# Will this change to a Trainium2 kernel pass its check?

The kernel runs 4 model parts in a row (eva02, gmlpl, whispd, pythia410) on the 8 cores of one Trainium2 chip. It is written with Tile and Bass and kept as a source tree under src/, which a build step joins into one file. The check builds it, runs it in the instruction-level simulator with the race detector on, and compares the outputs with a reference. The source before the change passes.

## The change

~~~diff
--- a/src/common/warm.py
+++ b/src/common/warm.py
@@ -16,14 +16,16 @@
     s.keep(s.primed, k.prime, k.ones)
 class Fill:
     def __init__(self, env):
-        self.env, self.left, self.held = env, [], []
+        self.env, self.first, self.left, self.held = env, [], [], []
     def add(self, work, needs=False):
         self.left.append((work, needs))
+    def urge(self, work):
+        self.first.append((work, False))
     def put(self, s, n=1, banks=(BANK,), hold=False):
-        found = bool(self.left)
-        for i in range(min(n, len(self.left))):
+        found = bool(self.first or self.left)
+        for i in range(min(n, len(self.first) + len(self.left))):
             bank = banks[i % len(banks)]
-            work, needs = self.left.pop(0)
+            work, needs = (self.first or self.left).pop(0)
             self.settle(s, None if needs else bank)
             wait(self.env.nc.tensor, *(s.used.values() if needs else [s.used.get(bank)]))
             body = work(s, bank)
--- a/src/eva02/attention.py
+++ b/src/eva02/attention.py
@@ -6,12 +6,12 @@
 from src.eva02 import config as c
 HALF = c.TOKENS // 2
 class Pipeline:
-    def __init__(self, env, p, k, wave, warmers=0):
-        self.env, self.nc, self.p, self.k, self.w = env, env.nc, p, k, p.w[wave]
+    def __init__(self, env, p, k, warmers=0):
+        self.env, self.nc, self.p, self.k = env, env.nc, p, k
         self.warmers = warmers
-        self.units = [(slot, h) for slot in c.WAVES[wave] for h in range(c.HEADS)]
+        self.units = [(p.w[w], i, h) for w, slots in c.WAVES.items() for i in range(len(slots)) for h in range(c.HEADS)]
         self.n = len(self.units)
-        self.round, self.turn, self.pair_of = 0, 0, []
+        self.round, self.turn, self.pair_of, self.ahead = 0, 0, [], False
     def use(self, s):
         self.s = s
         self.scored, self.top, self.expd, self.normed, self.turned, self.copied, self.valued = ({} for _ in range(7))
@@ -23,16 +23,16 @@
     def give(self, pair, tick):
         self.freed[pair] = tick
     def scores(self, u):
-        slot, h = self.units[u]
+        w, slot, h = self.units[u]
         nc, p, rows = self.nc, self.p, slice(64 * h, 64 * h + 64)
         pair, free = self.take()
         self.pair_of.append(pair)
         ps = self.env.arena.pair(pair, HALF)
         wait(nc.tensor, free)
         for i in range(2):
-            mm = nc.tensor.matmul(ps[:, i, :], lhsT=self.w.q[rows, u // 2 * 128:(u // 2 + 1) * 128], rhs=p.kk[rows, i * HALF:(i + 1) * HALF], start=True, stop=True)
+            mm = nc.tensor.matmul(ps[:, i, :], lhsT=w.q[rows, slot * 128:(slot + 1) * 128], rhs=p.kk[rows, i * HALF:(i + 1) * HALF], start=True, stop=True)
         t = self.scored[u] = self.s.pe(mm)
-        self.s.keep(t, self.w.q, p.kk, self.env.arena.pairs[pair])
+        self.s.keep(t, w.q, p.kk, self.env.arena.pairs[pair])
     def maximum(self, u):
         nc, p, pair = self.nc, self.p, self.pair_of[u]
         wait(nc.vector, self.scored.get(u), self.expd.get(u - 2))
@@ -70,31 +70,44 @@
         self.copied[u] = t
         self.s.keep(t, p.pt[i], self.env.arena.pairs[2])
     def values(self, u):
-        slot, h = self.units[u]
-        nc, p, rows, w = self.nc, self.p, slice(64 * h, 64 * h + 64), self.w
+        w, slot, h = self.units[u]
+        nc, p, rows = self.nc, self.p, slice(64 * h, 64 * h + 64)
         mix = self.env.arena.bank(6, 128)
-        wait(nc.tensor, self.copied.get(u), self.mixed.get(u // 2 - 1))
+        wait(nc.tensor, self.copied.get(u), self.mixed.get(u // 2 - 1), self.s.used.get(6))
         for j in range(c.SLOTS):
             mm = nc.tensor.matmul(mix[rows, :], lhsT=p.v[:, j, rows], rhs=p.pt[u % 2][:, j * 128:(j + 1) * 128], start=j == 0, stop=j == c.SLOTS - 1)
         t = self.valued[u] = self.s.pe(mm)
         self.s.keep(t, p.v, p.pt[u % 2], self.env.arena.pairs[3])
         if h == 1:
-            i = u // 2
             wait(nc.scalar, t)
-            t = self.mixed[i] = self.s.act(nc.scalar.activation(out=w.mixt[:, i * 128:(i + 1) * 128], in_=mix, func=Act.Identity, bias=p.cols("b_v")))
+            t = self.mixed[u // 2] = self.s.act(nc.scalar.activation(out=w.mixt[:, slot * 128:(slot + 1) * 128], in_=mix, func=Act.Identity, bias=p.cols("b_v")))
             self.s.keep(t, w.mixt, p.cols.cols, self.env.arena.pairs[3])
+            for half in range(2):
+                self.env.fill.urge(lambda s, bank, half=half: self.out(s, bank, w, slot, half, u // 2))
+    def out(self, s, bank, w, slot, half, i):
+        nc, p, ps, cols = self.nc, self.p, self.env.arena.bank(bank), slice(half * 512, half * 512 + 512)
+        wait(nc.tensor, self.mixed.get(i) if s is self.s else None)
+        t = s.pe(nc.tensor.matmul(ps, lhsT=w.mixt[:, slot * 128:(slot + 1) * 128], rhs=p.wo[:, cols], start=True, stop=True))
+        yield
+        on_dve = bank % 2 == 0
+        wait(nc.vector if on_dve else nc.scalar, t)
+        u = s.dve(nc.vector.tensor_copy(w.part[:, slot, cols], ps)) if on_dve else s.act(nc.scalar.copy(w.part[:, slot, cols], ps))
+        s.keep(t, w.mixt, p.wo)
+        s.keep(u, w.part)
+        return u
     def run(self, rounds):
         for _ in range(rounds):
-            r, self.round = self.round, self.round + 1
+            r = self.round
             if r == 0:
                 self.scores(0)
                 self.maximum(0)
                 self.exponential(0)
                 self.scores(1)
                 warm(self.env, self.s, self.k, 8)
-            if r + 1 < self.n:
+            if r + 1 < self.n and not self.ahead:
                 self.maximum(r + 1)
                 self.exponential(r + 1)
+            self.round, self.ahead = r + 1, False
             if r + 2 < self.n:
                 self.scores(r + 2)
             self.env.fill.put(self.s) or warm(self.env, self.s, self.k, self.warmers)
@@ -104,23 +117,18 @@
             if 0 <= r - 1 < self.n:
                 self.copy(r - 1)
                 self.values(r - 1)
-    def out(self, i):
-        nc, p, w, s = self.nc, self.p, self.w, self.s
-        pair, free = self.take()
-        ps = self.env.arena.pair(pair)
-        wait(nc.tensor, self.mixed.get(i), free)
-        for h in range(2):
-            mm = nc.tensor.matmul(ps[:, h, :], lhsT=w.mixt[:, i * 128:(i + 1) * 128], rhs=p.wo[:, h * 512:(h + 1) * 512], start=True, stop=True)
-        t = s.pe(mm)
-        wait(nc.vector, t)
-        a = s.dve(nc.vector.tensor_copy(w.part[:, i, 0:512], ps[:, 0, :]))
-        wait(nc.scalar, t)
-        b = s.act(nc.scalar.copy(w.part[:, i, 512:1024], ps[:, 1, :]))
-        self.give(pair, [a, b])
-        s.keep(t, w.mixt, p.wo)
-        s.keep([a, b], w.part, self.env.arena.pairs[pair])
+    def turn_over(self):
+        r, self.round = self.round, self.round + 1
+        self.env.fill.put(self.s)
+        self.copy(r - 1)
+        self.values(r - 1)
+        self.maximum(r + 1)
+        self.scores(r + 2)
+        self.env.fill.put(self.s, 2, (7, 6))
+        self.exponential(r + 1)
+        self.normalize(r)
+        self.transpose(r)
     def finish(self):
         self.run(self.n + 1 - self.round)
-        for i in range(self.w.n):
-            self.out(i)
+        self.env.fill.put(self.s, len(self.env.fill.first), (7, 6, 1, 0))
 
--- a/src/eva02/own.py
+++ b/src/eva02/own.py
@@ -3,7 +3,6 @@
 from src.common.norm import row_apply, row_stats
 from src.common.own import add_rows, seed_rows, sum_rows
 from src.common.section import wait
-from src.common.warm import warm
 from src.eva02 import config as c
 def high(x):
     return x[:].bitcast(BF16)[:, 1::2]
@@ -11,15 +10,19 @@
     ps = env.arena.pair(pair, 512, w.own)
     ticks = sum_rows(env, s, k, ps, w.land, w.n, 16, [(k.ones[:, :w.own], p.brow[0]), (k.ident[:w.own, :w.own], w.xo)])
     s.keep(ticks[-1], w.land, w.xo, p.brow[0], k.picks[16][0], k.ident, k.ones)
-    warm(env, s, k, 6 if w.name == "a" else 0)
     return ticks
-def norm_attention(env, s, k, w, pair, ticks):
+def norm_attention(env, s, k, w, pair, ticks, pipe=None):
     nc = env.nc
     ps = env.arena.pair(pair, 512, w.own)
     t = row_stats(env, s, w.ln, [(ps[:, h, :], ticks[h]) for h in range(2)], c.EPS)
+    if pipe:
+        pipe.maximum(pipe.round + 1)
     for h in range(2):
         wait(nc.scalar, w.ln.read[h])
         copied = s.act(nc.scalar.copy(w.x1[:, h * 512:(h + 1) * 512], ps[:, h, :]))
+    if pipe:
+        pipe.exponential(pipe.round + 1)
+        pipe.ahead = True
     done = row_apply(env, s, w.ln, w.xn[:], w.x1[:], [t, copied])
     s.keep(copied, env.arena.pairs[pair])
     s.keep(done, w.xn, w.x1)
--- a/src/eva02/steps.py
+++ b/src/eva02/steps.py
@@ -54,16 +54,18 @@
     if n:
         with Section(env, "pieces") as s:
             env.fill.put(s, n, banks)
-def attend(env, pipe, rounds=None):
+def attend(env, pipe, rounds=None, turn_over=False):
     with Section(env, "eva_attend") as s:
         pipe.use(s)
         pipe.run(rounds) if rounds else pipe.finish()
-def own_rows(env, k, p, wave, pair, idle=0):
-    pair = pair if isinstance(pair, int) else pair.take()[0]
-    with Section(env, f"eva_own_{wave}") as s:
-        warm(env, s, k, idle)
-        ticks = own.sum_attention(env, s, p, k, p.w[wave], pair)
-        own.norm_attention(env, s, k, p.w[wave], pair, ticks)
+        if turn_over:
+            pipe.turn_over()
+def own_rows(env, k, p, pipe):
+    pair = pipe.take()[0]
+    with Section(env, "eva_own_a") as s:
+        ticks = own.sum_attention(env, s, p, k, p.w["a"], pair)
+        own.norm_attention(env, s, k, p.w["a"], pair, ticks, pipe.use(s))
+        env.fill.put(s, 2, (7, 4))
 def own_norm(env, k, p, wave, pair):
     with Section(env, f"eva_own_{wave}") as s:
         own.norm_attention(env, s, k, p.w[wave], pair, [None, None])
@@ -90,9 +92,9 @@
     if w.n - 1 in slots:
         t = shared_stats.turn_out(env, s, k, w.hst, w.st_rows, 6, st, ready)
         s.keep(t, pairs[3])
-def gate(env, k, p, wave, slots):
+def gate(env, k, p, wave, slots, pair_of):
     with Section(env, f"eva_gate_{wave}") as s:
-        gate_slots(env, s, k, p, p.w[wave], slots)
+        gate_slots(env, s, k, p, p.w[wave], slots, pair_of)
 def gate_and_seeds(env, k, p, pair):
     with Section(env, "eva_gate_b") as s:
         gate_slots(env, s, k, p, p.w["b"], [0], extra=lambda: own.seed_ffn(env, s, p, k, p.w["a"], pair, True))
@@ -119,7 +121,8 @@
         if 0 in slots:
             ps_done, mv = shared_stats.collect(env, s, k, w.st_all, w.mv, w.n, 6, c.EPS)
             s.keep(ps_done, pairs[3])
-            warm(env, s, k, 8)
+            env.fill.put(s, 2)
+            warm(env, s, k, 2)
             ready = ffn.norm_hidden(env, s, p, k, w, mv, (4, 5, 6), ps_done)
             s.keep(s.now("act"), p.cols2.cols)
         used = {}
@@ -131,7 +134,7 @@
         done, mv = shared_stats.collect(env, s, k, w.st_all, w.mv, w.n, 6, c.EPS)
         s.keep(done, env.arena.pairs[3])
         s.keep(mv, w.mv)
-        warm(env, s, k, 4)
+        env.fill.put(s, 2)
 def finish(env, k, p, wave, pair, norm, idle=0):
     w = p.w[wave]
     with Section(env, f"eva_out_{wave}") as s:
--- a/src/gmlpl/steps.py
+++ b/src/gmlpl/steps.py
@@ -10,8 +10,8 @@
     with Section(env, "gmlp_ahead") as s:
         t = p.cols.turn(env, k.ident, s)
         s.keep(t, pairs[3], p.cols.cols)
-        done = spatial.turn_positions(env, s, p, k, (4, 5))
-        s.keep(done[-2:], pairs[2])
+        done = spatial.turn_positions(env, s, p, k, (2, 3))
+        s.keep(done[-2:], pairs[1])
 def project_in(env, k, p, wave, idle=0, main=True):
     w, pairs = p.w[wave], env.arena.pairs
     with Section(env, f"gmlp_in_{wave}") as s:
@@ -41,7 +41,7 @@
         ps_done, mv = shared_stats.collect(env, s, k, w.st_all, w.mv, w.n, 6, c.EPS)
         s.keep(ps_done, pairs[3])
         done = between(s)
-        warm(env, s, k, 3)
+        env.fill.put(s, len(env.fill.left) - 9)
         wait(env.nc.tensor, done)
         env.fill.put(s, 3, (7, 3, 2))
         warm(env, s, k, 1)
--- a/src/schedule.py
+++ b/src/schedule.py
@@ -34,7 +34,7 @@
 TO_DRAM = "R (b a) d -> S b (R a) d"
 def program(env, k, stream, e, g, w, q):
     ea, eb, ga, gb = e.w["a"], e.w["b"], g.w["a"], g.w["b"]
-    pa, pb = Pipeline(env, e, k, "a", 2), Pipeline(env, e, k, "b", 2)
+    pipe = Pipeline(env, e, k, 2)
     e.cols2.clear(env)
     w.cols.clear(env)
     eload.first(env, e, stream)
@@ -46,32 +46,31 @@
     eload.third(env, e, stream)
     gload.weights(env, g, stream)
     with meet(env, "a", ea.land[:]) as m:
-        eva.attend(env, pa)
+        eva.attend(env, pipe, 4, turn_over=True)
         m.scatter(ea.part[:], a=16)
     eva.columns(env, k, e.cols2, w.cols)
     k.select(env)
     with meet(env, "a", ea.rows[:]) as m:
-        eva.attend(env, pb, 3)
-        eva.own_rows(env, k, e, "a", pb)
+        eva.attend(env, pipe, 3)
+        eva.own_rows(env, k, e, pipe)
         m.gather(ea.xn[:], SPREAD, a=16)
     wload.attention_weights(env, w, stream, after=ea.x1)
     wload.output_weights(env, w, stream, "o")
     with meet(env, "b", eb.land[:]) as m:
         eva.low(env, e, "a")
-        eva.attend(env, pb)
+        eva.attend(env, pipe)
         m.scatter(eb.part[:], a=16)
     with meet(env, "a", ea.st_all[:]) as m:
         eva.gate_and_sums(env, k, e, 2)
         m.gather(ea.st_rows[:], STATS)
     wload.ffn_weights(env, w, stream, after=ea.ht)
     with meet(env, "b", eb.rows[:]) as m:
-        eva.pieces(env, len(env.fill.left))
         eva.own_norm(env, k, e, "b", 2)
         m.gather(eb.xn[:], SPREAD, a=16)
+    eva.pieces(env, 3, (7, 6, 0))
     with meet(env, "a", ea.land[:]) as m:
-        eva.down(env, k, e, "a", idle=4)
+        eva.down(env, k, e, "a")
         m.scatter(ea.part[:], a=16)
-    wload.output_weights(env, w, stream, "co", after=ea.hidt)
     eva.gate_and_seeds(env, k, e, 1)
     with meet(env, "a", ga.rows[:], env.y0[0:2]) as m:
         eva.finish(env, k, e, "a", 1, OwnNorm(env, ga))
@@ -79,7 +78,7 @@
         m.gather(ea.out[:], TO_DRAM, a=16)
     last = LastSlot(env, e, k, eb, 0)
     with meet(env, "b", eb.st_all[:]) as m:
-        eva.gate(env, k, e, "b", [1])
+        eva.gate(env, k, e, "b", [1], (0, 2))
         eva.gate_last(env, last)
         gmlp.ahead(env, k, g)
         eva.finish_last(env, last)
@@ -89,6 +88,7 @@
         m.gather(ga.st_rows[:], STATS)
     wenter.residual_rows(env, w)
     eva.store(env, ea)
+    wload.output_weights(env, w, stream, "co")
     pload.values(env, q, stream, 0)
     pload.down(env, q, stream, 0)
     gmlp.project_main(env, k, g, "a")
@@ -127,8 +127,8 @@
         whisp.join(env, k, w, enter)
         m.gather(w.xn2[:], whisp.TO_ALL)
         m.gather(gb.st_rows[:], STATS)
+    eva.columns(env, k, q.cols)
     pythia.turn_keys(env, k, q, pcache.CHUNKS[:3])
-    eva.columns(env, k, q.cols)
     pcache.clear(env, q)
     with meet(env, "a", w.land[:, 0, :], w.y[:]) as m:
         whisp.feed_forward(env, k, w)
--- a/src/whispd/steps.py
+++ b/src/whispd/steps.py
@@ -58,7 +58,7 @@
         seed(env, k, ps, c.OWN, p.brow[1], [(mine, p.hi), (mine, p.lo)])
         def beside():
             prime(env, s, k, Act.Gelu_apprx_tanh)
-            env.fill.put(s, 1)
+            env.fill.put(s, 2, (7, 6))
         t = cross_attention.join(env, s, p, beside)
         u = cross_attention.turn_mix(env, s, p, k, 4, t)
         ticks = back(env, s, ps, p.cmixt, p.wco, u)
~~~

## Review

The diff moves wload.output_weights for "co" in src/schedule.py from before gate_and_seeds to after eva.store and drops its argument after=ea.hidt. This look asks where output_weights is defined and where fill.add, fill.put and fill.left stand over the whole of src/.

~~~text
$ grep -rnE 'output_weights|fill\.(add|put|left|held|first)|Fill\(|hidt|\bwco\b|\.settle\(' src
src/gmlpl/steps.py:46:        env.fill.put(s, 3, (7, 3, 2))
src/gmlpl/pieces.py:10:            env.fill.add(lambda s, bank, kt=kt: self.turn(s, bank, kt))
src/gmlpl/pieces.py:12:            env.fill.add(lambda s, bank, i=i: self.gate(s, bank, i), needs=i == 0)
src/gmlpl/pieces.py:14:            env.fill.add(lambda s, bank, m=m: self.main(s, bank, m))
src/gmlpl/pieces.py:68:            fill.add(lambda s, bank, m=m: self.mix(s, bank, m))
src/gmlpl/pieces.py:71:                fill.add(lambda s, bank, i=i, h=h: self.partial(s, bank, i, h), needs=i + h == 0)
src/schedule.py:58:    wload.output_weights(env, w, stream, "o")
src/schedule.py:68:        eva.pieces(env, len(env.fill.left))
src/schedule.py:74:    wload.output_weights(env, w, stream, "co", after=ea.hidt)
src/schedule.py:147:        eva.pieces(env, len(env.fill.left))
src/schedule.py:166:        stream, env.fill = Stream(env), Fill(env)
src/common/warm.py:27:            self.settle(s, None if needs else bank)
src/common/warm.py:33:                self.settle(s, bank)
src/common/section.py:38:            self.env.fill.settle(self)
src/whispd/source.py:8:            fill.add(lambda s, bank, kt=kt: self.turn(s, bank, kt))
src/whispd/source.py:11:                fill.add(lambda s, bank, g=g, h=h: self.keys(s, bank, g, h), needs=g + h == 0)
src/whispd/source.py:13:            fill.add(lambda s, bank, i=i: self.values(s, bank, i))
src/whispd/plan.py:35:        self.wco = t("w_wco", [128, c.KT, c.D])
src/whispd/steps.py:19:        env.fill.put(s, len(env.fill.left), (7, 5))
src/whispd/steps.py:55:        env.fill.put(s, 2, (7, 6))
src/whispd/steps.py:61:            env.fill.put(s, 1)
src/whispd/steps.py:64:        ticks = back(env, s, ps, p.cmixt, p.wco, u)
src/whispd/steps.py:65:        s.keep(ticks[-1], p.cmixt, p.wco, p.brow[1], p.hi, p.lo, k.own[c.OWN], k.ones)
src/whispd/steps.py:67:        env.fill.put(s, len(env.fill.left), (6, 7))
src/whispd/load.py:19:def output_weights(env, p, stream, name, after=None):
src/whispd/load.py:20:    tile = {"o": p.wo, "co": p.wco}[name]
src/whispd/cross_attention.py:18:    env.fill.put(s, 1, hold=True)
src/whispd/cross_attention.py:25:    env.fill.settle(s)
src/pythia410/steps.py:12:        env.fill.put(s, 2) or warm(env, s, k, 8)
src/pythia410/steps.py:15:        env.fill.put(s, 1) or warm(env, s, k, 2)
src/pythia410/attention.py:14:    env.fill.put(s, 1) or warm(env, s, k, 3)
src/eva02/plan.py:65:        self.hidt = t(f"e_hidt_{w}", [c.FFW, c.FFK, n * 128])
src/eva02/steps.py:56:            env.fill.put(s, n, banks)
src/eva02/attention.py:64:        if u % 3 == 0 or self.env.fill.left:
src/eva02/attention.py:100:            self.env.fill.put(self.s) or warm(self.env, self.s, self.k, self.warmers)
src/eva02/pieces.py:9:            fill.add(lambda s, bank, j=j: self.turn_hidden(s, bank, j))
src/eva02/pieces.py:12:                fill.add(lambda s, bank, i=i, h=h: self.down_half(s, bank, i, h), needs=i + h == 0)
src/eva02/pieces.py:21:        u = s.act(nc.scalar.activation(out=w.hidt[:, j, :], in_=ps, func=Act.Identity, scale=p.cols2("g_hid", j), bias=p.cols2("b_hid", j)))
src/eva02/pieces.py:23:        s.keep(u, w.hidt, p.cols2.cols)
src/eva02/pieces.py:29:            mm = nc.tensor.matmul(ps, lhsT=w.hidt[:, j, i * 128:(i + 1) * 128], rhs=p.wdown[:, j, cols], start=j == 0, stop=j == c.FFK - 1)
(46 lines in all)
~~~

The grep placed output_weights at src/whispd/load.py:19-20 and tile wco at src/whispd/plan.py:35, and listed the fill.put calls it could fit. A moved load could overwrite a live tile if wco lies on another tile's bytes. This look asks how src/whispd/plan.py places wco and its neighbours.

~~~text
$ cat -n src/whispd/plan.py | sed -n '1,70p'
1	from src.common.arena import F32
2	from src.common.columns import Columns
3	from src.common.norm import NormBuffers
4	from src.whispd import config as c
5	class Plan:
6	    def __init__(self, env, k):
7	        a, s = env.arena, env.src
8	        t = a["side"].take
9	        self.wckv = t("w_wckv", [128, c.KT, 2, c.COLS])
10	        self.wqkv = t("w_wqkv", [128, c.KT, 3, c.COLS])
11	        env.whisp_kept = a["side"].at
12	        self.wcq = t("w_wcq", [128, c.KT, c.COLS])
13	        self.wup = t("w_wup", [128, c.KT, c.FF])
14	        self.wdown = t("w_wdown", [128, c.FK, c.D])
15	        at = a["side"].at
16	        self.ckt = [t(f"w_ckt{g}", [n, c.SRC]) for g, (_, n) in enumerate(c.GROUPS)]
17	        self.cv = t("w_cv", [128, c.ST, c.COLS])
18	        env.whisp_source = at, a["side"].at
19	        self.bv = t("w_bv", [1, 2, c.COLS])
20	        self.brow = [t(f"w_brow{i}", [1, c.D]) for i in range(3)]
21	        self.mask = t("w_mask", [c.T, c.T])
22	        self.pay = t("w_pay", [c.T, c.PAY], F32)
23	        at = a["side"].at
24	        self.pd = t("w_pd", [c.T, c.D])
25	        self.y2own = t("w_y2own", [c.OWN, c.D])
26	        a["side"].rewind(at)
27	        self.hi = t("w_hi", [c.T, c.D])
28	        self.lo = t("w_lo", [c.T, c.D])
29	        at = env.whisp_outputs = a["side"].at
30	        self.mem = t("w_mem", [128, c.ST, c.D])
31	        self.memt = t("w_memt", [128, c.KT, c.SRC])
32	        end = a["side"].at
33	        a["side"].rewind(at)
34	        self.wo = t("w_wo", [128, c.KT, c.D])
35	        self.wco = t("w_wco", [128, c.KT, c.D])
36	        assert a["side"].at == end
37	        self.hid = t("w_hid", [128, c.FK, c.T])
38	        self.land = t("w_land", [c.T, 1, c.D])
39	        vec = [(n, s("whispd_" + n), 128) for n in ("g_a", "b_a", "g_c", "b_c", "g_m", "b_m", "b_up")]
40	        for n in ("b_q", "b_k", "b_cq", "b_ck"):
41	            vec += [(f"{n}{g}", env.ins["whispd_" + n][x:x + m], m) for g, (x, m) in enumerate(c.GROUPS)]
42	        self.cols = Columns(env, a["side"], "w", 6, vec)
43	        self.tokens(env, k)
44	    def tokens(self, env, k):
45	        zone = env.arena["main"]
46	        zone.rewind(env.main_free)
47	        t = zone.take
48	        at = zone.at
49	        self.mix = t("w_mix", [c.HALF, c.COLS])
50	        zone.rewind(at)
51	        self.pays = t("w_pays", [c.OWN, 8, c.PAY], F32)
52	        zone.rewind(at)
53	        self.x0 = t("w_x0", [c.OWN, c.D])
54	        self.y1 = t("w_y1", [c.OWN, c.D])
55	        self.xn2 = t("w_xn2", [c.OWN, c.D])
56	        at = zone.at
57	        self.y = t("w_y", [c.T, c.D])
58	        env.whisp_y = at, zone.at
59	        zone.rewind(at)
60	        self.xb = t("w_xb", [c.T, c.D])
61	        self.xn = t("w_xn", [c.T, c.D])
62	        self.ln = [NormBuffers(zone, f"w_ln{i}", n, c.D, k.power) for i, n in enumerate((c.T, c.T, c.OWN))]
63	        self.ht = t("w_ht", [128, c.KT, c.T])
64	        self.q = [t(f"w_q{g}", [n, c.T]) for g, (_, n) in enumerate(c.GROUPS)]
65	        self.kt = [t(f"w_kt{g}", [n, c.T]) for g, (_, n) in enumerate(c.GROUPS)]
66	        self.v = t("w_v", [c.T, c.COLS])
67	        self.neg = t("w_neg", [c.T, c.HEADS], F32)
68	        self.sum = t("w_sum", [c.T, c.HEADS], F32)
69	        self.p = t("w_p", [c.HALF, c.HEADS, c.T])
70	        self.pt = t("w_pt", [c.T, c.HEADS, c.HALF])
~~~

Lines 29-36 rewind the side zone, so wo and wco take the bytes of mem and memt. First hazard: loads of wo and wco overwrite mem and memt before the source pieces have read them. This look asks how many pieces src/whispd/source.py adds and which read mem and memt.

~~~text
$ cat -n src/whispd/source.py | sed -n '1,60p'
1	from concourse.mybir import ActivationFunctionType as Act
2	from src.common.section import wait
3	from src.whispd import config as c
4	class Source:
5	    def __init__(self, env, p, k, fill):
6	        self.env, self.nc, self.p, self.k = env, env.nc, p, k
7	        for kt in range(c.KT):
8	            fill.add(lambda s, bank, kt=kt: self.turn(s, bank, kt))
9	        for g in range(len(c.GROUPS)):
10	            for h in range(2):
11	                fill.add(lambda s, bank, g=g, h=h: self.keys(s, bank, g, h), needs=g + h == 0)
12	        for i in range(c.ST):
13	            fill.add(lambda s, bank, i=i: self.values(s, bank, i))
14	    def turn(self, s, bank, kt):
15	        nc, p = self.nc, self.p
16	        ps = self.env.arena.bank16(bank, c.SRC)
17	        for i in range(c.ST):
18	            tr = nc.tensor.transpose(ps[:, i * 128:(i + 1) * 128], p.mem[:, i, kt * 128:(kt + 1) * 128], self.k.ident[:])
19	        t = s.pe(tr)
20	        yield
21	        wait(nc.scalar, t)
22	        u = s.act(nc.scalar.copy(p.memt[:, kt, :], ps))
23	        s.keep(t, p.mem, self.k.ident)
24	        s.keep(u, p.memt)
25	        return u
26	    def keys(self, s, bank, g, h):
27	        nc, p, (x, m) = self.nc, self.p, c.GROUPS[g]
28	        ps, cols = self.env.arena.bank(bank, 384, m), slice(h * 384, (h + 1) * 384)
29	        for kt in range(c.KT):
30	            mm = nc.tensor.matmul(ps, lhsT=p.wckv[:, kt, 0, x:x + m], rhs=p.memt[:, kt, cols], start=kt == 0, stop=kt == c.KT - 1)
31	        t = s.pe(mm)
32	        yield
33	        wait(nc.scalar, t)
34	        u = s.act(nc.scalar.activation(out=p.ckt[g][:, cols], in_=ps, func=Act.Identity, bias=p.cols(f"b_ck{g}")))
35	        s.keep(t, p.wckv, p.memt)
36	        s.keep(u, p.ckt[g], p.cols.cols)
37	        return u
38	    def values(self, s, bank, i):
39	        nc, p = self.nc, self.p
40	        ps = self.env.arena.bank(bank, c.COLS)
41	        nc.tensor.matmul(ps, lhsT=self.k.ones[:], rhs=p.bv[:, 1, :], start=True, stop=False)
42	        for kt in range(c.KT):
43	            mm = nc.tensor.matmul(ps, lhsT=p.memt[:, kt, i * 128:(i + 1) * 128], rhs=p.wckv[:, kt, 1, :], start=False, stop=kt == c.KT - 1)
44	        t = s.pe(mm)
45	        yield
46	        wait(nc.scalar, t)
47	        u = s.act(nc.scalar.copy(p.cv[:, i, :], ps))
48	        s.keep(t, p.memt, p.wckv, self.k.ones, p.bv)
49	        s.keep(u, p.cv)
50	        return u
~~~

The lines add one turn piece per c.KT, two keys pieces per group and one values piece per c.ST; turn reads mem, keys and values read memt. Their counts and the timing of the loads decide the overlap. This look asks, in src/schedule.py, where the pieces are added, where they run and where wo and wco are loaded.

~~~text
$ cat -n src/schedule.py | sed -n '35,112p'
35	def program(env, k, stream, e, g, w, q):
36	    ea, eb, ga, gb = e.w["a"], e.w["b"], g.w["a"], g.w["b"]
37	    pa, pb = Pipeline(env, e, k, "a", 2), Pipeline(env, e, k, "b", 2)
38	    e.cols2.clear(env)
39	    w.cols.clear(env)
40	    eload.first(env, e, stream)
41	    wload.mask(env, w)
42	    eload.second(env, e, stream)
43	    wload.source(env, w, stream)
44	    eva.project(env, k, e)
45	    Source(env, w, k, env.fill)
46	    eload.third(env, e, stream)
47	    gload.weights(env, g, stream)
48	    with meet(env, "a", ea.land[:]) as m:
49	        eva.attend(env, pa)
50	        m.scatter(ea.part[:], a=16)
51	    eva.columns(env, k, e.cols2, w.cols)
52	    k.select(env)
53	    with meet(env, "a", ea.rows[:]) as m:
54	        eva.attend(env, pb, 3)
55	        eva.own_rows(env, k, e, "a", pb)
56	        m.gather(ea.xn[:], SPREAD, a=16)
57	    wload.attention_weights(env, w, stream, after=ea.x1)
58	    wload.output_weights(env, w, stream, "o")
59	    with meet(env, "b", eb.land[:]) as m:
60	        eva.low(env, e, "a")
61	        eva.attend(env, pb)
62	        m.scatter(eb.part[:], a=16)
63	    with meet(env, "a", ea.st_all[:]) as m:
64	        eva.gate_and_sums(env, k, e, 2)
65	        m.gather(ea.st_rows[:], STATS)
66	    wload.ffn_weights(env, w, stream, after=ea.ht)
67	    with meet(env, "b", eb.rows[:]) as m:
68	        eva.pieces(env, len(env.fill.left))
69	        eva.own_norm(env, k, e, "b", 2)
70	        m.gather(eb.xn[:], SPREAD, a=16)
71	    with meet(env, "a", ea.land[:]) as m:
72	        eva.down(env, k, e, "a", idle=4)
73	        m.scatter(ea.part[:], a=16)
74	    wload.output_weights(env, w, stream, "co", after=ea.hidt)
75	    eva.gate_and_seeds(env, k, e, 1)
76	    with meet(env, "a", ga.rows[:], env.y0[0:2]) as m:
77	        eva.finish(env, k, e, "a", 1, OwnNorm(env, ga))
78	        m.gather(ga.xn[:], SPREAD, a=16)
79	        m.gather(ea.out[:], TO_DRAM, a=16)
80	    last = LastSlot(env, e, k, eb, 0)
81	    with meet(env, "b", eb.st_all[:]) as m:
82	        eva.gate(env, k, e, "b", [1])
83	        eva.gate_last(env, last)
84	        gmlp.ahead(env, k, g)
85	        eva.finish_last(env, last)
86	        m.gather(eb.st_rows[:], STATS)
87	    with meet(env, "a", ga.st_all[:]) as m:
88	        gmlp.project_in(env, k, g, "a", main=False)
89	        m.gather(ga.st_rows[:], STATS)
90	    wenter.residual_rows(env, w)
91	    eva.store(env, ea)
92	    pload.values(env, q, stream, 0)
93	    pload.down(env, q, stream, 0)
94	    gmlp.project_main(env, k, g, "a")
95	    eva.collect_hidden(env, k, e, "b")
96	    EvaPieces(env, e, k, eb).down(env.fill)
97	    with meet(env, "a", w.land[:, 0, :], ga.land[:], w.xb[:], env.y1[0:2], eb.land[:], w.mg[:]) as m:
98	        gmlp.mix(env, k, g, lambda s: normalize(env, s, eb, None))
99	        m.scatter(g.part3[:], whisp.TO_OWNERS, a=wc.OWN)
100	        gmlp.partials(env, k, g)
101	        m.scatter(ga.part[:], a=16)
102	        whisp.enter_rows(env, k, w, g.bout, 1)
103	        m.gather(w.y1[:], whisp.TO_ALL)
104	        eva.pieces(env, 3, (7, 5))
105	        gmlp.finish(env, k, g, "a", ea.out, 1)
106	        m.gather(ga.out[:], TO_DRAM, a=16)
107	        pload.keys(env, q, stream, pcache.CHUNKS, after=w.xb)
108	        whisp.self_norm(env, k, w)
109	        m.scatter(eb.part[:], a=16)
110	        pload.values(env, q, stream, 1)
111	        pload.down(env, q, stream, 1)
112	        whisp.self_attend(env, k, w)
~~~

The diff changes the gate, down, attend and own_rows steps of src/eva02/steps.py, and grep showed src/eva02/steps.py:56 as the put of eva.pieces. The number of pieces consumed by each section depends on these bodies. This look asks where eva.low, down and gate_slots put pieces.

~~~text
$ cat -n src/eva02/steps.py | sed -n '48,127p'
48	        free = None
49	        for cols in sets:
50	            wait(env.nc.tensor, free)
51	            free = cols.turn(env, k.ident, s)
52	            s.keep(free, cols.cols, env.arena.pairs[3])
53	def pieces(env, n, banks=(7, 6)):
54	    if n:
55	        with Section(env, "pieces") as s:
56	            env.fill.put(s, n, banks)
57	def attend(env, pipe, rounds=None):
58	    with Section(env, "eva_attend") as s:
59	        pipe.use(s)
60	        pipe.run(rounds) if rounds else pipe.finish()
61	def own_rows(env, k, p, wave, pair, idle=0):
62	    pair = pair if isinstance(pair, int) else pair.take()[0]
63	    with Section(env, f"eva_own_{wave}") as s:
64	        warm(env, s, k, idle)
65	        ticks = own.sum_attention(env, s, p, k, p.w[wave], pair)
66	        own.norm_attention(env, s, k, p.w[wave], pair, ticks)
67	def own_norm(env, k, p, wave, pair):
68	    with Section(env, f"eva_own_{wave}") as s:
69	        own.norm_attention(env, s, k, p.w[wave], pair, [None, None])
70	def low(env, p, wave):
71	    with Section(env, f"eva_low_{wave}") as s:
72	        own.low(env, s, p.w[wave])
73	def gate_slots(env, s, k, p, w, slots, pair_of=(0, 1, 0), extra=None, beside=None):
74	    pairs = env.arena.pairs
75	    g = ffn.Gate(env, s, p, k, w, {i: pair_of[i] for i in slots})
76	    ready = None
77	    if 0 in slots:
78	        ready = turn_slots(env, s, k, w.rows, w.ht, (4, 5, 6), p.cols2, "g_m", "b_m", (1, 3, 5), g.block, extra=extra)
79	        s.keep(ready[-3:], pairs[2], pairs[3])
80	        s.keep(ready, p.cols2.cols)
81	    else:
82	        for kt in range(c.KT):
83	            g.block(kt)
84	    prime(env, s, k, Act.Silu)
85	    env.rank_on(env.nc.vector)
86	    for i in slots:
87	        st = g.activate(i)
88	    if beside:
89	        beside()
90	    if w.n - 1 in slots:
91	        t = shared_stats.turn_out(env, s, k, w.hst, w.st_rows, 6, st, ready)
92	        s.keep(t, pairs[3])
93	def gate(env, k, p, wave, slots):
94	    with Section(env, f"eva_gate_{wave}") as s:
95	        gate_slots(env, s, k, p, p.w[wave], slots)
96	def gate_and_seeds(env, k, p, pair):
97	    with Section(env, "eva_gate_b") as s:
98	        gate_slots(env, s, k, p, p.w["b"], [0], extra=lambda: own.seed_ffn(env, s, p, k, p.w["a"], pair, True))
99	def gate_last(env, last):
100	    with Section(env, "eva_gate_last") as s:
101	        last.start(s)
102	def finish_last(env, last):
103	    with Section(env, "eva_gate_out") as s:
104	        last.finish(s)
105	def gate_and_sums(env, k, p, pair):
106	    w = p.w["b"]
107	    with Section(env, "eva_gate_a") as s:
108	        ticks = []
109	        def sums():
110	            ticks.extend(own.sum_attention(env, s, p, k, w, pair))
111	            s.keep(ticks, env.arena.pairs[pair])
112	        gate_slots(env, s, k, p, p.w["a"], range(2), beside=sums)
113	def down(env, k, p, wave, slots=None, idle=0):
114	    w, pairs = p.w[wave], env.arena.pairs
115	    slots = range(w.n) if slots is None else slots
116	    with Section(env, f"eva_down_{wave}") as s:
117	        warm(env, s, k, idle)
118	        ready = None
119	        if 0 in slots:
120	            ps_done, mv = shared_stats.collect(env, s, k, w.st_all, w.mv, w.n, 6, c.EPS)
121	            s.keep(ps_done, pairs[3])
122	            warm(env, s, k, 8)
123	            ready = ffn.norm_hidden(env, s, p, k, w, mv, (4, 5, 6), ps_done)
124	            s.keep(s.now("act"), p.cols2.cols)
125	        used = {}
126	        for i in slots:
127	            used[i] = ffn.down_slot(env, s, p, w, i, i % 2, ready, used.get(i - 2))
~~~

Schedule lines 45-98 show Source pieces added before attention, with "co" loading after line 91 in the changed order; piece counts remain open, as do PSUM banks 4, 6, 7. This look, following c.KT, c.GROUPS and c.ST, asks for the numbers in the config files and for each construction of piece lists.

~~~text
$ grep -rnE '^(GROUPS|COLS|KT|ST|SRC|D|WAVES|HEADS|SLOTS|TOKENS|FFK|BANK)\b|Pieces\(|Pieces |_pieces|Source\(|\.mix\(fill|\.main\(|first = |^[A-Z, ]+ = .*' src
src/gmlpl/config.py:2:D = 768
src/gmlpl/config.py:3:KT = D // 128
src/gmlpl/config.py:4:CH = 384
src/gmlpl/config.py:5:CK = CH // 128
src/gmlpl/config.py:6:INNER = 3072
src/gmlpl/config.py:7:TILES = 4
src/gmlpl/config.py:8:TOKENS = 128 * TILES
src/gmlpl/config.py:9:EPS = 1e-5
src/gmlpl/config.py:10:WAVES = {"a": (0, 1), "b": (2, 3)}
src/gmlpl/config.py:11:OWN = 32
src/gmlpl/config.py:12:SHARDS = {"gmlpl_g_s0": (ALL8,), "gmlpl_b_s0": (ALL8,), "gmlpl_w_out0": (ALL8, None)}
src/gmlpl/pieces.py:14:            env.fill.add(lambda s, bank, m=m: self.main(s, bank, m))
src/schedule.py:13:from src.eva02.pieces import Pieces as EvaPieces
src/schedule.py:19:from src.gmlpl.pieces import Enter, Pieces as GmlpPieces
src/schedule.py:32:ZONES = (("const", 1792), ("front", 43520), ("main", 22528), ("wave_a", 33920), ("wave_b", 44288), ("side", 58496), ("link", 8192))
src/schedule.py:33:ORDERED = {mybir.EngineType.PE, mybir.EngineType.Activation, mybir.EngineType.DVE, mybir.EngineType.Pool}
src/schedule.py:45:    Source(env, w, k, env.fill)
src/schedule.py:96:    EvaPieces(env, e, k, eb).down(env.fill)
src/schedule.py:142:    GmlpPieces(env, g, k, gb).output(env.fill)
src/common/norm.py:4:STATS = 6
src/common/warm.py:2:BANK = 7
src/common/arena.py:3:WIDTH = {BF16: 2, F32: 4, U8: 1}
src/common/arena.py:4:BASE = 16512
src/common/arena.py:5:TOP = 229312
src/common/arena.py:6:HOME = (0, 0, 1, 1, 2, 2, 3, 4)
src/common/stream.py:1:RING = 12
src/common/env.py:4:CORES = 8
src/common/env.py:5:GROUPS = [list(range(CORES))]
src/common/env.py:6:AX = mybir.AxisListType
src/common/exchange.py:3:SCATTER = "R (S a) b n -> S (R a) b n"
src/common/exchange.py:4:SPREAD = "R (b a) n -> S (R a) b n"
src/common/exchange.py:5:STATS = "R p f -> S p R f"
src/whispd/config.py:3:D = 768
src/whispd/config.py:4:KT = D // 128
src/whispd/config.py:5:T = 96
src/whispd/config.py:6:HALF = 48
src/whispd/config.py:7:OWN = 12
src/whispd/config.py:8:HEADS = 3
src/whispd/config.py:9:HD = 64
src/whispd/config.py:10:COLS = HEADS * HD
(86 lines in all)
~~~

The schedule lines showed that "co" loses after=ea.hidt when the load moves, and grep placed the load function at src/whispd/load.py:19. This look asks what that load waits on, since memt lies under wco.

~~~text
$ cat -n src/whispd/load.py | sed -n '1,45p'
1	from concourse.mybir import AluOpType as Alu
2	from src.whispd import config as c
3	def by_k(env, n):
4	    return env.src("whispd_w_" + n).rearrange("(k p) n -> p k n", p=128)
5	def source(env, p, stream):
6	    s = env.src
7	    stream.load(
8	        [(p.mem, p.mem[:], s("whispd_mem").rearrange("(i p) d -> p i d", p=128))],
9	        [(p.wckv, p.wckv[:, :, i, :], by_k(env, n)) for i, n in enumerate(("ck", "cv"))],
10	        p.cols.loads() + [(p.bv, p.bv[:, i, :], s("whispd_b_" + n).unsqueeze(0)) for i, n in enumerate(("v", "cv"))])
11	def attention_weights(env, p, stream, after=None):
12	    s = env.src
13	    stream.load(
14	        [(p.wqkv, p.wqkv[:, :, i, :], by_k(env, n)) for i, n in enumerate(("k", "q", "v"))],
15	        [(p.wcq, p.wcq[:], by_k(env, "cq"))],
16	        [(p.brow[i], p.brow[i][:], s("whispd_b_" + n).unsqueeze(0)) for i, n in enumerate(("o", "co", "down"))], after=after)
17	def ffn_weights(env, p, stream, after=None):
18	    stream.load([(p.wup, p.wup[:], by_k(env, "up"))], [(p.wdown, p.wdown[:], by_k(env, "down"))], after=after)
19	def output_weights(env, p, stream, name, after=None):
20	    tile = {"o": p.wo, "co": p.wco}[name]
21	    stream.load([(tile, tile[:], by_k(env, name))], after=after)
22	def mask(env, p):
23	    nc = env.nc
24	    nc.gpsimd.memset(p.mask[:], 0.0)
25	    nc.gpsimd.affine_select(out=p.mask[:], in_=p.mask[:], pattern=[[-1, c.T]], compare_op=Alu.is_ge, fill=c.MASK, base=0, channel_multiplier=1)
~~~

Grep placed fill.settle at src/common/section.py:38, and the keep calls in src/whispd/source.py name mem and memt there. Whether a later load waits for the kept reads depends on that class. This look asks how Section turns keep into ordering.

~~~text
$ cat -n src/common/section.py | sed -n '1,80p'
1	from collections import namedtuple
2	Tick = namedtuple("Tick", "line n")
3	class Line:
4	    def __init__(self, tc, name, step=1):
5	        self.sem, self.step, self.n = tc.alloc_semaphore(name), step, 0
6	    def mark(self, inst):
7	        inst.then_inc(self.sem, self.step)
8	        self.n += self.step
9	        return Tick(self, self.n)
10	    @property
11	    def now(self):
12	        return Tick(self, self.n)
13	def flat(ticks):
14	    for t in ticks:
15	        if isinstance(t, (list, tuple)) and not isinstance(t, Tick):
16	            yield from flat(t)
17	        elif t is not None:
18	            yield t
19	def wait(engine, *ticks):
20	    top = {}
21	    for t in flat(ticks):
22	        if t.n > top.get(t.line, 0):
23	            top[t.line] = t.n
24	    for line, n in top.items():
25	        engine.wait_ge(line.sem, n)
26	class Section:
27	    def __init__(self, env, name):
28	        self.env, self.name, self.done = env, name, {}
29	        self.lines, self.kept, self.used, self.primed = env.lines, {}, {}, None
30	    def __enter__(self):
31	        for line in self.lines.values():
32	            line.n = 0
33	        self.guard = self.env.tc.tile_critical(name=self.name, done=self.done)
34	        self.guard.__enter__()
35	        return self
36	    def __exit__(self, *error):
37	        if error[0] is None:
38	            self.env.fill.settle(self)
39	            for (_, line), (tensor, n) in self.kept.items():
40	                self.done.setdefault((line.sem, n), []).append(tensor[:])
41	            for line in self.lines.values():
42	                if line.n:
43	                    self.done.setdefault((line.sem, line.n), [])
44	        return self.guard.__exit__(*error)
45	    def pe(self, inst):
46	        return self.lines["pe"].mark(inst)
47	    def act(self, inst):
48	        return self.lines["act"].mark(inst)
49	    def dve(self, inst):
50	        return self.lines["dve"].mark(inst)
51	    def pool(self, inst):
52	        return self.lines["pool"].mark(inst)
53	    def now(self, name):
54	        return self.lines[name].now
55	    def keep(self, ticks, *tensors):
56	        for tick in flat([ticks]):
57	            for tensor in tensors:
58	                key = tensor.name, tick.line
59	                if tick.n > self.kept.get(key, (None, 0))[1]:
60	                    self.kept[key] = tensor, tick.n
~~~

section.py lines 33-40 put each kept tensor, with a semaphore count, in the dict given to tile_critical as done; a read emitted in a later section is not in it. Following stream.load in whispd/load.py:21, this look asks when src/common/stream.py emits a load and on what it waits.

~~~text
$ cat -n src/common/stream.py | sed -n '1,60p'
1	RING = 12
2	class Stream:
3	    def __init__(self, env, ring=RING):
4	        self.env = env
5	        self.sems = [env.tc.alloc_semaphore(f"load_{i}") for i in range(ring)]
6	        self.next = 0
7	        self.queues = {"sp": env.nc.sync, "act": env.nc.scalar}
8	    def load(self, *groups, queue="sp", after=None):
9	        issue = self.queues[queue]
10	        done = {}
11	        with self.env.tc.tile_critical(name="load", done=done):
12	            if after is not None:
13	                issue.keepalive_nop([issue.lower_ap(after[:])])
14	            for group in groups:
15	                sem = self.sems[self.next % len(self.sems)]
16	                self.next += 1
17	                count = 0
18	                for _, out, src in group:
19	                    issue.dma_start(out=out, in_=src).then_inc(sem, 16)
20	                    count += 16
21	                done[(sem, count)] = list({id(t): t[:] for t, _, _ in group}.values())
22	                if after is not None:
23	                    done[(sem, count)].append(after[:])
24	                    after = None
~~~

stream.py lines 11-21 emit the DMA where the call stands, waiting on nothing but what tile_critical adds once after is absent. Still open are the group and wave counts, which the 40-line cap cut off, and how the arena makes tensors. This look asks for those constants and allocation lines.

~~~text
$ grep -rnE '^(WAVES|GROUPS|ST|SLOTS|HEADS|FFK|SRC|TOKENS) = .*[({/0-9]|tc\.(tile|alloc|sbuf|psum)|alloc_(sbuf|psum)|memref|bass\.|def (take|rewind|put|settle|use|bank|collect_hidden|project_in)\(|return self$|^    def between|add_dep|fill\.urge' src
src/gmlpl/config.py:8:TOKENS = 128 * TILES
src/gmlpl/config.py:10:WAVES = {"a": (0, 1), "b": (2, 3)}
src/gmlpl/plan.py:26:        vec += [("b_u", env.ins["gmlpl_b_in0"][bass.ds(me * c.CH, c.CH)], 128)]
src/gmlpl/steps.py:15:def project_in(env, k, p, wave, idle=0, main=True):
src/gmlpl/load.py:6:    win = [(p.win, p.win[:, :, i, :], by_k(s("gmlpl_w_in0")[:, bass.ds(me * c.CH + i * c.INNER, c.CH)])) for i in (1, 0)]
src/gmlpl/load.py:9:        (p.bv, p.bv[:], env.ins["gmlpl_b_in0"][bass.ds(me * c.CH + c.INNER, c.CH)].unsqueeze(0)),
src/common/warm.py:22:    def put(self, s, n=1, banks=(BANK,), hold=False):
src/common/warm.py:35:    def settle(self, s, bank=None):
src/common/section.py:5:        self.sem, self.step, self.n = tc.alloc_semaphore(name), step, 0
src/common/section.py:33:        self.guard = self.env.tc.tile_critical(name=self.name, done=self.done)
src/common/section.py:35:        return self
src/common/arena.py:10:    def take(self, name, shape, dtype=BF16):
src/common/arena.py:16:        tensor = self.nc.alloc_sbuf_tensor_at(name, list(shape), dtype, offset=self.at)
src/common/arena.py:20:    def rewind(self, to=None):
src/common/arena.py:26:        self.slab = nc.alloc_sbuf_tensor("arena", [128, TOP - nc.sbuf_base], U8)
src/common/arena.py:32:        self.pairs = [nc.alloc_psum_tensor(f"banks{i}", [128, 1 + (i < 3), 512], F32) for i in range(5)]
src/common/arena.py:37:    def bank(self, i, n=512, rows=128):
src/common/stream.py:5:        self.sems = [env.tc.alloc_semaphore(f"load_{i}") for i in range(ring)]
src/common/stream.py:11:        with self.env.tc.tile_critical(name="load", done=done):
src/common/constants.py:33:            nc.gpsimd.tensor_copy(tile[:], self.ident[:8 * a, bass.ds(me * a, a)])
src/common/constants.py:34:        nc.gpsimd.tensor_copy(self.half[:], self.ident[:96, bass.ds(me // 4 * 48, 48)])
src/common/env.py:5:GROUPS = [list(range(CORES))]
src/whispd/self_attention.py:12:    mine = bass.ds(env.rank_on(nc.vector) // 4 * c.HALF, c.HALF)
src/whispd/config.py:8:HEADS = 3
src/whispd/config.py:11:GROUPS = ((0, 128), (128, 64))
src/whispd/config.py:12:SRC = 768
src/whispd/config.py:13:ST = SRC // 128
src/whispd/enter.py:8:    nc.sync.dma_start(out=p.x0[:], in_=rows[bass.ds(env.rank_on(nc.sync) * c.OWN, c.OWN), 1, 0:c.D])
src/build.py:13:SRC = Path(__file__).resolve().parent
src/eva02/config.py:2:SLOTS = len(ORDER)
src/eva02/config.py:3:TOKENS = 128 * SLOTS
src/eva02/config.py:6:HEADS = 2
src/eva02/config.py:12:WAVES = {"a": (0, 1), "b": (2, 3, 4)}
src/eva02/steps.py:128:def collect_hidden(env, k, p, wave):
src/eva02/attention.py:15:    def use(self, s):
src/eva02/attention.py:19:        return self
src/eva02/attention.py:20:    def take(self):
src/eva02/load.py:18:            rows.append((w.xo, w.xo[16 * i:16 * i + 16, :], s("eva02_x")[bass.ds(me * 16 + c.ORDER[slot] * 128, 16), :]))
~~~

c.GROUPS has two entries and SRC is 768, so six turn, four keys and six values pieces, sixteen; WAVES gives ten units; arena.py:16 places tensors at fixed offsets. This look asks whether lib/concourse orders aliased SBUF tensors by address, and what a read of another tensor's bytes raises.

~~~text
$ grep -rnE '[Oo]verlap|another tensor|stale|belongs to|uninitiali[sz]ed read|last writer|byte range|alias' lib/concourse
(library or docs, not printed)
~~~

The lines shown of that grep point to alias pair and hazard counters at lib/concourse/tile_rust.pyi:1074-1076 and to no bad-read message. Four values pieces appear to follow the "co" load. This look asks what lib/concourse/tile_rust.pyi says of hazards between tensors on shared bytes, which separates a race from a bad read.

~~~text
$ cat -n lib/concourse/tile_rust.pyi | sed -n '1030,1100p'
(library or docs, not printed)
~~~

tile_rust.pyi:1070-1076 declares two counters: one for pairs of accessed tensors that have bytes in common under separate names, hand-placed SBUF tensors among them, and one for the hazards of such pairs that were put in order; so a race between the wco load and the memt reads seems less likely. It names no bad-read error. The later reads then follow the load. This verdict asks whether the check reports values pieces reading memt's bytes after wco has taken them.

## Verdict

1. plan.py:29-36 with config D=SRC=768, ST=KT=6 puts wo on mem and wco on memt. 2. source.py:7-13 adds 6 turn, 4 keys (two groups, config.py:11) and 6 values pieces: 16. Turn reads mem; keys and values read memt. 3. Before, schedule.py:68 emptied the list ahead of the "co" load at line 74. 4. Now urged outputs go first. From the list, rounds 0-2 take 3, rounds 5-6 take 2, own_rows takes 1, round 8 takes 1: 7. Six turns therefore precede the "o" load at line 58, so mem is closed. 5. pieces takes 3 and down takes 2: 12. No put between down and the moved load is visible in the diff or the printed lines; one grep was cut at 40 of 46 lines. Values 2 to 5 remain. 6. The "co" load stands after eva.store. stream.py:11-21 emits it there; section.py:39-40 lists the reads kept in sections already closed, not later ones. collect_hidden then runs two values pieces and gmlp.mix, with len(left)-9, likely the last two. They read memt after wco took its bytes. 7. tile_rust.pyi:1070-1076 declares a counter of ordered alias hazards, so a race is less likely than a bad read. 8. Open: the PSUM banks of urged outputs, the order of turn_over, and the columns swap. These weigh less than step 6.

Forecast: bad read.

## The check

~~~text
tile_stack_eva02_gmlpl_whispd_pythia410.py: 50 modules, 2689 lines
E   concourse.bass_interp.WorkerFailure: Worker process crashed during simulation: 1 (exit code 1), 2 (exit code 1), 4 (exit code 1), 5 (exit code 1), 6 (exit code 1), 7 (exit code 1), 8 (exit code 1)
E   Worker 1 raised RuntimeError: Attempt to read data for sbuf tensor timed_kernel/w_memt_274 (id: 174) accessed memory that's potentially conflicting with
E     - timed_kernel/w_wco_276 (debug: Some(OpDebugInfo(OpDebugInfoData { op_name: None, tensorizer_id: None, filename: Some("tile_stack_eva02_gmlpl_whispd_pythia410.py"), lineno: Some(103), bass_funcname: Some("common_arena__Zone.take"), kernel_name: Some("test_tile_stack_eva02_gmlpl_whispd_pythia410:timed_kernel"), 
E    [len(self.mem_ids) = 259]
E   caused by RuntimeError: in instruction I-2015: OpDebugInfo(OpDebugInfoData { op_name: None, tensorizer_id: None, filename: Some("tile_stack_eva02_gmlpl_whispd_pythia410.py"), lineno: Some(1152), bass_funcname: Some("whispd_source__Source.values"), kernel_name: Some("test_tile_stack_eva02_gmlpl_whispd_pythia410:timed_kernel"), 
E   (The other workers' errors are in this exception's `raised`, and on stderr.)
1 failed
~~~

## Finding the cause

The output answers the overlap question: Source.values reads w_memt while w_wco holds the bytes, as weighed. The wckv tile is also read by those late pieces. This look asks whether the pythia loads standing beside the moved load take bytes of wckv, memt or other source tiles.

~~~text
$ grep -rnE 'whisp_kept|whisp_outputs|whisp_source|main_free|rewind\(|arena\["side"\]|env\.whisp_y|arena\["link"\]' src
src/gmlpl/plan.py:29:            a["wave_" + w].rewind()
src/common/arena.py:20:    def rewind(self, to=None):
src/whispd/plan.py:11:        env.whisp_kept = a["side"].at
src/whispd/plan.py:18:        env.whisp_source = at, a["side"].at
src/whispd/plan.py:26:        a["side"].rewind(at)
src/whispd/plan.py:29:        at = env.whisp_outputs = a["side"].at
src/whispd/plan.py:33:        a["side"].rewind(at)
src/whispd/plan.py:46:        zone.rewind(env.main_free)
src/whispd/plan.py:50:        zone.rewind(at)
src/whispd/plan.py:52:        zone.rewind(at)
src/whispd/plan.py:58:        env.whisp_y = at, zone.at
src/whispd/plan.py:59:        zone.rewind(at)
src/whispd/plan.py:78:        zone.rewind(start)
src/whispd/plan.py:80:        zone.rewind(start)
src/whispd/plan.py:83:        zone.rewind(start)
src/whispd/plan.py:85:        zone.rewind(start)
src/pythia410/plan.py:9:        zone.rewind()
src/pythia410/plan.py:13:        zone.rewind(env.block_diagonal)
src/pythia410/plan.py:15:        a["front"].rewind()
src/pythia410/plan.py:19:        a["front"].rewind(env.gmlp_positions[0])
src/pythia410/plan.py:23:        zone.rewind()
src/pythia410/plan.py:34:        assert zone.at <= env.whisp_kept
src/pythia410/plan.py:35:        zone.rewind(env.whisp_source[0])
src/pythia410/plan.py:37:        assert zone.at <= env.whisp_source[1]
src/pythia410/plan.py:38:        zone.rewind(env.whisp_outputs)
src/pythia410/plan.py:42:        zone.rewind(env.main_free)
src/pythia410/plan.py:46:        assert zone.at <= env.whisp_y[0]
src/pythia410/plan.py:47:        zone.rewind(env.whisp_y[1])
src/eva02/plan.py:20:        a["front"].rewind()
src/eva02/plan.py:29:        env.main_free = a["main"].at
src/eva02/plan.py:66:        self.out = env.arena["link"].take(f"e_out_{w}", [own, c.D])
~~~

The grep showed that src/pythia410/plan.py:35 and 38 rewind a zone onto whisp_source and whisp_outputs, and that line 34 asserts that the zone has stayed within whisp_kept. Tensors placed below whisp_kept may share bytes with wckv, which values pieces still read in gmlp.mix. This look asks which pythia tensors lie there and therefore which loads must come after the last values piece.

~~~text
$ cat -n src/pythia410/plan.py | sed -n '1,60p'
1	from src.common.arena import F32
2	from src.common.columns import Columns
3	from src.common.norm import NormBuffers
4	from src.pythia410 import config as c
5	class Plan:
6	    def __init__(self, env, k):
7	        a, s = env.arena, env.src
8	        zone = a["wave_a"]
9	        zone.rewind()
10	        self.kt = zone.take("p_kt", [128, c.B, c.KEYS])
11	        self.kc = [zone.take(f"p_kc{i}", [128, c.CHUNK, c.COLS]) for i in range(c.B // c.CHUNK)]
12	        assert zone.at <= env.block_diagonal
13	        zone.rewind(env.block_diagonal)
14	        self.qd = zone.take("p_qd", [128, c.B, 2 * c.B])
15	        a["front"].rewind()
16	        self.vc = [a["front"].take(f"p_vc{i}", [128, n, c.COLS]) for i, n in enumerate(c.SPLIT)]
17	        self.wdown = [None, a["front"].take("p_wdown1", [128, c.FK, c.D // 2])]
18	        assert a["front"].at <= env.gmlp_weights
19	        a["front"].rewind(env.gmlp_positions[0])
20	        self.wdown[0] = a["front"].take("p_wdown0", [128, c.FK, c.D // 2])
21	        assert a["front"].at <= env.gmlp_positions[1]
22	        zone = a["side"]
23	        zone.rewind()
24	        t = zone.take
25	        self.wqkv = t("p_wqkv", [128, c.KT, 3, c.COLS])
26	        self.wo = t("p_wo", [128, c.D])
27	        self.bqkv = t("p_bqkv", [1, 3, c.COLS])
28	        self.cs = t("p_cs", [c.B, 2, c.ROT])
29	        self.tab = t("p_tab", [c.B, 2, 4, c.ROT])
30	        self.ha = t("p_ha", [128, c.KT, c.B])
31	        self.hm = t("p_hm", [128, c.KT, c.B])
32	        vec = [(n, s("pythia410_" + n), 128) for n in ("g_a", "b_a", "g_m", "b_m", "b_up")]
33	        self.cols = Columns(env, zone, "p", 6, vec)
34	        assert zone.at <= env.whisp_kept
35	        zone.rewind(env.whisp_source[0])
36	        self.brow = [t(f"p_brow{i}", [1, c.D]) for i in range(2)]
37	        assert zone.at <= env.whisp_source[1]
38	        zone.rewind(env.whisp_outputs)
39	        self.wup = t("p_wup", [128, c.KT, c.FF])
40	        self.hid = t("p_hid", [128, c.FK, c.B])
41	        zone = a["main"]
42	        zone.rewind(env.main_free)
43	        t = zone.take
44	        self.part = t("p_part", [c.B, c.D])
45	        self.land = t("p_land", [c.B, 1, c.D])
46	        assert zone.at <= env.whisp_y[0]
47	        zone.rewind(env.whisp_y[1])
48	        self.x = t("p_x", [c.B, c.D])
49	        self.xn = t("p_xn", [c.B, c.D])
50	        self.ln = NormBuffers(zone, "p_ln", c.B, c.D, k.power)
51	        self.rt = t("p_rt", [c.B, 4, 4, c.ROT], F32)
52	        self.qkv = t("p_qkv", [c.B, 3, c.COLS])
53	        self.vt = t("p_vt", [128, c.B])
54	        self.neg = t("p_neg", [2 * c.B, 1], F32)
55	        self.sum = t("p_sum", [2 * c.B, 1], F32)
56	        self.p = t("p_p", [2 * c.B, c.KEYS])
57	        self.pt = t("p_pt", [128, 2 * c.B])
58	        self.pn = t("p_pn", [1, 2 * c.B])
59	        self.new = t("p_new", [128, c.B], F32)
60	        self.mixt = t("p_mixt", [128, c.B])
~~~

plan.py:22-25 puts pythia's wqkv at the start of the side zone, over whispd's wckv, while values and down tensors sit in the front zone; so wckv is overlaid by a tensor whose load line is not yet printed. This look asks where those loads stand after gmlp.mix and where wco is first needed.

~~~text
$ cat -n src/schedule.py | sed -n '94,165p'
94	    gmlp.project_main(env, k, g, "a")
95	    eva.collect_hidden(env, k, e, "b")
96	    EvaPieces(env, e, k, eb).down(env.fill)
97	    with meet(env, "a", w.land[:, 0, :], ga.land[:], w.xb[:], env.y1[0:2], eb.land[:], w.mg[:]) as m:
98	        gmlp.mix(env, k, g, lambda s: normalize(env, s, eb, None))
99	        m.scatter(g.part3[:], whisp.TO_OWNERS, a=wc.OWN)
100	        gmlp.partials(env, k, g)
101	        m.scatter(ga.part[:], a=16)
102	        whisp.enter_rows(env, k, w, g.bout, 1)
103	        m.gather(w.y1[:], whisp.TO_ALL)
104	        eva.pieces(env, 3, (7, 5))
105	        gmlp.finish(env, k, g, "a", ea.out, 1)
106	        m.gather(ga.out[:], TO_DRAM, a=16)
107	        pload.keys(env, q, stream, pcache.CHUNKS, after=w.xb)
108	        whisp.self_norm(env, k, w)
109	        m.scatter(eb.part[:], a=16)
110	        pload.values(env, q, stream, 1)
111	        pload.down(env, q, stream, 1)
112	        whisp.self_attend(env, k, w)
113	        m.gather(w.mix[:], STATS)
114	    enter = Enter(env, g, k, gb)
115	    with meet(env, "a", gb.rows[:], w.pays[:]) as m:
116	        norm = OwnNorm(env, gb)
117	        eva.finish(env, k, e, "b", 2, norm)
118	        whisp.cross_enter(env, k, w, lambda s: norm.apply(s, eb.out, None))
119	        m.gather(gb.xn[:], SPREAD, a=16)
120	        whisp.cross_attend(env, k, w)
121	        m.scatter(w.pay[:], "R (S a) n -> S a R n", a=wc.OWN)
122	    pload.attention_weights(env, q, stream, after=w.mixt)
123	    pload.up(env, q, stream)
124	    gmlp.store(env, ga)
125	    pload.bias_rows(env, q, stream)
126	    with meet(env, "a", w.xn[:], gb.st_all[:]) as m:
127	        whisp.join(env, k, w, enter)
128	        m.gather(w.xn2[:], whisp.TO_ALL)
129	        m.gather(gb.st_rows[:], STATS)
130	    eva.columns(env, k, q.cols)
131	    pythia.turn_keys(env, k, q, pcache.CHUNKS[:3])
132	    pcache.clear(env, q)
133	    with meet(env, "a", w.land[:, 0, :], w.y[:]) as m:
134	        whisp.feed_forward(env, k, w)
135	        m.scatter(w.pd[:], whisp.TO_OWNERS, a=wc.OWN)
136	        whisp.seed_finish(env, k, w)
137	        gmlp.norm_gate(env, k, g, "b")
138	        pythia.turn_keys(env, k, q, pcache.CHUNKS[3:], (4, 5), (0, 1, 2))
139	        whisp.finish(env, k, w)
140	        m.gather(w.y2own[:], whisp.TO_ALL)
141	    pcache.tables(env, q)
142	    GmlpPieces(env, g, k, gb).output(env.fill)
143	    eva.pieces(env, 3)
144	    with meet(env, "a", env.y0[2:5], gb.land[:], q.land[:, 0, :], env.y1[2:4], q.y[:]) as m:
145	        m.gather(eb.out[:], TO_DRAM, a=16)
146	        pythia.tokens(env, k, q, w.y)
147	        eva.pieces(env, len(env.fill.left))
148	        m.scatter(gb.part[:], a=16)
149	        pythia.attend(env, k, q)
150	        m.scatter(q.part[:], whisp.TO_OWNERS, a=pc.OWN)
151	        whisp.store(env, w)
152	        eva.store(env, eb)
153	        gmlp.finish(env, k, g, "b", eb.out, 2)
154	        m.gather(gb.out[:], TO_DRAM, a=16)
155	        pythia.finish(env, k, q)
156	        m.gather(q.yown[:], whisp.TO_ALL)
157	    gmlp.store(env, gb)
158	    pythia.store(env, q)
159	def run(tc, ins, outs):
160	    env = Env(tc, ins, outs, ZONES)
161	    nc = env.nc
162	    env.y0 = nc.dram_tensor("y0_all", [ec.SLOTS, 128, ec.D], dt.bfloat16)
163	    env.y1 = nc.dram_tensor("y1_all", [gc.TILES, 128, gc.D], dt.bfloat16)
164	    with tc.manual_schedule(engines=ORDERED):
165	        k = Constants(env, env.arena["const"])
~~~

attention_weights for pythia at schedule.py:122 stands after gmlp.mix, and whisp.join at line 127 is where grep's steps.py:64 reads wco. A load placed after gmlp.mix needs mix to drain every source piece. This look asks how many pieces mix puts, and in what order.

~~~text
$ cat -n src/gmlpl/steps.py | sed -n '8,62p'
8	def ahead(env, k, p):
9	    pairs = env.arena.pairs
10	    with Section(env, "gmlp_ahead") as s:
11	        t = p.cols.turn(env, k.ident, s)
12	        s.keep(t, pairs[3], p.cols.cols)
13	        done = spatial.turn_positions(env, s, p, k, (2, 3))
14	        s.keep(done[-2:], pairs[1])
15	def project_in(env, k, p, wave, idle=0, main=True):
16	    w, pairs = p.w[wave], env.arena.pairs
17	    with Section(env, f"gmlp_in_{wave}") as s:
18	        warm(env, s, k, idle)
19	        v = project.GateHalf(env, s, p, k, w)
20	        ready = turn_slots(env, s, k, w.rows, w.ht, (4, 5, 6), p.cols, "g_a", "b_a", (1, 3, 5), v.block)
21	        s.keep(ready, p.cols.cols)
22	        s.keep(ready[-3:], pairs[2], pairs[3])
23	        prime(env, s, k, Act.Gelu_apprx_tanh)
24	        st = v.activate()
25	        t = shared_stats.turn_out(env, s, k, w.vst, w.st_rows, 6, st, ready)
26	        s.keep(t, pairs[3])
27	        if main:
28	            s.keep(project.main_half(env, s, p, w, (2, 3, 4), ready), pairs[1], pairs[2])
29	def project_main(env, k, p, wave):
30	    with Section(env, f"gmlp_main_{wave}") as s:
31	        s.keep(project.main_half(env, s, p, p.w[wave], (2, 3, 4)), *env.arena.pairs[1:3])
32	def norm_gate(env, k, p, wave):
33	    w = p.w[wave]
34	    with Section(env, f"gmlp_norm_{wave}") as s:
35	        done, mv = shared_stats.collect(env, s, k, w.st_all, w.mv, w.n, 6, c.EPS)
36	        s.keep(done, env.arena.pairs[3])
37	        spatial.norm_gate(env, s, p, w, mv)
38	def mix(env, k, p, between):
39	    w, pairs = p.w["a"], env.arena.pairs
40	    with Section(env, "gmlp_mix_a") as s:
41	        ps_done, mv = shared_stats.collect(env, s, k, w.st_all, w.mv, w.n, 6, c.EPS)
42	        s.keep(ps_done, pairs[3])
43	        done = between(s)
44	        env.fill.put(s, len(env.fill.left) - 9)
45	        wait(env.nc.tensor, done)
46	        env.fill.put(s, 3, (7, 3, 2))
47	        warm(env, s, k, 1)
48	        normed = spatial.norm_gate(env, s, p, w, mv)
49	        mixed = spatial.mix(env, s, p, k, w, (4, 5, 6), normed, ps_done)
50	        s.keep(mixed, pairs[2], pairs[3], w.u)
51	        t = output.partial(env, s, p, w, slice(1, 192, 2), 96, 0, p.part3, mixed)
52	        s.keep(t, p.part3)
53	def partials(env, k, p):
54	    w = p.w["a"]
55	    with Section(env, "gmlp_partials_a") as s:
56	        for i in range(w.n):
57	            t = output.partial(env, s, p, w, slice(i * 128, (i + 1) * 128), 128, (2, 0)[i], w.part[:, i, :], [None] * c.CK)
58	            s.keep(t, w.part)
59	def finish(env, k, p, wave, x, pair):
60	    with Section(env, f"gmlp_out_{wave}") as s:
61	        output.own_rows(env, s, p, k, p.w[wave], x[:c.OWN, :c.D], pair)
62	        s.keep(s.now("pe"), x)
~~~

gmlp.mix at steps.py:44 puts all but nine pieces, then three more, so line 44 drains every source piece only if the Eva list holds at least nine. This look asks for c.FFK, the Eva list's additions and any pop of pieces elsewhere in eva02.

~~~text
$ grep -rnE 'FFK|fill\.|FFW' src/eva02
src/eva02/config.py:10:FFK, FFW = 3, 112
src/eva02/plan.py:22:        self.wdown = t("e_wdown", [c.FFW, c.FFK, c.D])
src/eva02/plan.py:27:        vec = [(n, s("eva02_" + n), 128) for n in ("g_m", "b_m")] + [(n, s("eva02_" + n), c.FFW) for n in ("g_hid", "b_hid")]
src/eva02/plan.py:65:        self.hidt = t(f"e_hidt_{w}", [c.FFW, c.FFK, n * 128])
src/eva02/steps.py:56:            env.fill.put(s, n, banks)
src/eva02/steps.py:68:        env.fill.put(s, 2, (7, 4))
src/eva02/steps.py:124:            env.fill.put(s, 2)
src/eva02/steps.py:137:        env.fill.put(s, 2)
src/eva02/attention.py:64:        if u % 3 == 0 or self.env.fill.left:
src/eva02/attention.py:86:                self.env.fill.urge(lambda s, bank, half=half: self.out(s, bank, w, slot, half, u // 2))
src/eva02/attention.py:113:            self.env.fill.put(self.s) or warm(self.env, self.s, self.k, self.warmers)
src/eva02/attention.py:122:        self.env.fill.put(self.s)
src/eva02/attention.py:127:        self.env.fill.put(self.s, 2, (7, 6))
src/eva02/attention.py:133:        self.env.fill.put(self.s, len(self.env.fill.first), (7, 6, 1, 0))
src/eva02/pieces.py:8:        for j in range(c.FFK):
src/eva02/pieces.py:9:            fill.add(lambda s, bank, j=j: self.turn_hidden(s, bank, j))
src/eva02/pieces.py:12:                fill.add(lambda s, bank, i=i, h=h: self.down_half(s, bank, i, h), needs=i + h == 0)
src/eva02/pieces.py:15:        ps = self.env.arena.bank16(bank, w.n * 128, c.FFW)
src/eva02/pieces.py:17:            tr = nc.tensor.transpose(ps[:, i * 128:(i + 1) * 128], w.hid[:, i, j * c.FFW:(j + 1) * c.FFW], self.k.ident[:])
src/eva02/pieces.py:28:        for j in range(c.FFK):
src/eva02/pieces.py:29:            mm = nc.tensor.matmul(ps, lhsT=w.hidt[:, j, i * 128:(i + 1) * 128], rhs=p.wdown[:, j, cols], start=j == 0, stop=j == c.FFK - 1)
src/eva02/ffn.py:72:    for j in range(c.FFK):
src/eva02/ffn.py:73:        ps = a.bank16(banks[j], w.n * 128, c.FFW)
src/eva02/ffn.py:75:            tr = nc.tensor.transpose(ps[:, i * 128:(i + 1) * 128], w.hid[:, i, j * c.FFW:(j + 1) * c.FFW], k.ident[:])
src/eva02/ffn.py:92:        for j in range(c.FFK):
src/eva02/ffn.py:93:            mm = nc.tensor.matmul(ps[:, h, :], lhsT=w.hidt[:, j, i * 128:(i + 1) * 128], rhs=p.wdown[:, j, h * 512:(h + 1) * 512], start=j == 0, stop=j == c.FFK - 1)
src/eva02/load.py:25:    stream.load([(p.wdown, p.wdown[:], s("eva02_w_down").rearrange("(j p) n -> p j n", p=c.FFW))])
~~~

FFK is 3 and plan wave b has three slots, so the Eva list holds 3 + 6 = 9 pieces and gmlp.mix drains every source piece left at steps.py:44. The change's aim of spreading source pieces stays. This run asks whether moving the load behind gmlp.mix cures the read of memt.

The message names a read of w_memt in Source.values finding bytes of w_wco. src/whispd/plan.py:29-36 places wco on memt. Of 6 turn, 4 keys and 6 values pieces, the changed attention and own_rows take 7, pieces 3 and down 2, so 4 values pieces remain when the schedule emits the "co" load after eva.store. Two run in collect_hidden and two in gmlp.mix (src/gmlpl/steps.py:44 puts all but the nine Eva pieces). stream.py:11-21 emits the DMA where the call stands, so it follows the reads already kept but precedes these. The change replaced eva.pieces(env, len(env.fill.left)), which drained the list, and moved the load too little. Behind gmlp.mix no source piece is left, and whisp.join at schedule.py:127 uses wco later.

~~~diff
--- a/src/schedule.py
+++ b/src/schedule.py
@@ -88,7 +88,6 @@
         m.gather(ga.st_rows[:], STATS)
     wenter.residual_rows(env, w)
     eva.store(env, ea)
-    wload.output_weights(env, w, stream, "co")
     pload.values(env, q, stream, 0)
     pload.down(env, q, stream, 0)
     gmlp.project_main(env, k, g, "a")
@@ -104,6 +103,7 @@
         eva.pieces(env, 3, (7, 5))
         gmlp.finish(env, k, g, "a", ea.out, 1)
         m.gather(ga.out[:], TO_DRAM, a=16)
+        wload.output_weights(env, w, stream, "co")
         pload.keys(env, q, stream, pcache.CHUNKS, after=w.xb)
         whisp.self_norm(env, k, w)
         m.scatter(eb.part[:], a=16)
~~~

The build is likely accepted and the read of w_memt should no longer meet w_wco, since all source pieces come before the load. The check then likely passes; what stays less certain is the PSUM bank use of the urged outputs, which the stopped run may not have reached fully.

~~~text
tile_stack_eva02_gmlpl_whispd_pythia410.py: 50 modules, 2689 lines
Relative error of output 0 in the simulator: 5.331e-03
Relative error of output 1 in the simulator: 6.434e-03
Relative error of output 2 in the simulator: 7.829e-03
Relative error of output 3 in the simulator: 8.282e-03
1 passed
~~~

The fix was run again with one part left out at a time (lines of the changed kernel):
- src/schedule.py:91: needed; without it: E   concourse.bass_interp.WorkerFailure: Worker process crashed during simulation: 1 (exit code 1), 2 (exit code 1), 3 (exit code 1), 5 (exit code 1), 7 (exit code 1), 8 (exit code 1)
- src/schedule.py:107: needed; without it: E   concourse.bass_interp.WorkerFailure: Worker process crashed during simulation: 1 (exit code 1), 3 (exit code 1), 4 (exit code 1), 6 (exit code 1), 7 (exit code 1), 8 (exit code 1)

## Why

In src/whispd/plan.py:29-36, wco takes the bytes of memt, which the keys and values pieces of src/whispd/source.py read. The change no longer empties fill.left before the "co" load: by count, twelve of the sixteen source pieces run ahead of it, and four values pieces follow, two in collect_hidden and two in gmlp.mix. In the first run, worker 1 raised in Source.values, on a read of w_memt in conflict with w_wco; its message does not show which of the four pieces it was. Moving only that load to after the first gmlp.finish, behind gmlp.mix, where src/gmlpl/steps.py:44 puts all but the nine Eva pieces, made the check pass.

In these runs, loading wco while source pieces that read memt still waited in fill.left failed, and loading it after the last of them held.

Read before the verdict: src/whispd/plan.py:1-70, src/whispd/source.py:1-60, src/schedule.py:35-112, src/eva02/steps.py:48-127, src/whispd/load.py:1-45, src/common/section.py:1-80, src/common/stream.py:1-60, lib/concourse/tile_rust.pyi:1030-1100.
